# Will this change to a Trainium2 kernel pass its check?

The kernel runs 3 model parts in a row (beit, dsv2, gptneo) on the 8 cores of one Trainium2 chip. It is written with Tile and Bass and kept as a source tree under src/, which a build step joins into one file. The check builds it, runs it in the instruction-level simulator with the race detector on, and compares the outputs with a reference. The source before the change passes.

## The change

~~~diff
--- a/src/beit/attention.py
+++ b/src/beit/attention.py
@@ -18,7 +18,7 @@
         softmax.rows(env, p[:], s[:])
         for r in range(TT):
             nc.tensor.transpose(turned[:, h, r, :], p[:, r * 128 : (r + 1) * 128], env.k["eye"])
-        env.evac.copy(pT[:, h], turned[:, h])
+        nc.scalar.copy(pT[:, h], turned[:, h])
     mix = env.ps.take(SMALL, (128,))
     for h in range(HEADS):
         lanes = slice(h * DH, (h + 1) * DH)
--- a/src/common/consts.py
+++ b/src/common/consts.py
@@ -1,8 +1,8 @@
 from src.common.arena import Buf
 from src.common.types import ALU, AX, BF, F32, P
-COLS = {"eye": P, "flip": P, "turn": P, "mask": P, "ones": P, "fold": 16}
+COLS = {"eye": P, "flip": P, "turn": P, "mask": P, "ones": P, "fold": 16, "twin": P, "twin_turn": P}
 NEVER = -(2.0**100)
-BUFS = [Buf("const.all", (sum(COLS.values()),), BF, "start", "end"), Buf("const.wide", (P + 1,), F32, "start", "neo.attention"), Buf("const.power", (16,), F32, "start", "end")]
+BUFS = [Buf("const.all", (sum(COLS.values()),), BF, "start", "end"), Buf("const.wide", (P + 1,), F32, "start", "neo.attention")]
 class Consts:
     def __init__(self, nc, arena):
         self.all, self.start, at = arena["const.all"], {}, 0
@@ -17,11 +17,12 @@
         nc.gpsimd.memset(self["ones"], 1.0)
         for c in range(0, P, 32):
             nc.gpsimd.tensor_copy(self["turn"][:, c : c + 32], self["eye"][:, c ^ 32 : (c ^ 32) + 32])
+        for n, half in (("twin", 64), ("twin_turn", 64)):
+            for c in (0, half):
+                nc.gpsimd.tensor_copy(self[n][:, c : c + half], self["turn" if n == "twin_turn" else "eye"][:, :half])
         wide = arena["const.wide"]
         nc.gpsimd.tensor_copy(wide[:, :P], self["eye"])
         nc.gpsimd.memset(wide[:, P:], 1.0)
-        self.power = arena["const.power"]
-        nc.gpsimd.memset(self.power[:], -0.5)
         self.eye32, self.ones32 = wide[:, :P], wide[:, P:]
         with nc.allow_low_precision("sums of one 1 and zeros"):
             nc.vector.tensor_reduce(self["fold"], self["eye"].rearrange("p (r t) -> p t r", t=16), axis=AX.X, op=ALU.add)
--- a/src/common/norms.py
+++ b/src/common/norms.py
@@ -2,9 +2,10 @@
 from src.common.matmul import accumulate
 from src.common.types import ACT, ALU, BF, F32
 CHUNK = 512
-def rsqrt(env, v, n):
-    out = env.small.tile([128, n], F32, name="rsqrt")
-    env.nc.gpsimd.tensor_tensor(out[:], v, env.k.power[:, :n], ALU.pow)
+def rsqrt(env, v, shape, scale=1.0, eps=0.0):
+    out = env.small.tile([128, *shape], F32, name="rsqrt")
+    env.nc.scalar.activation(out[:], v, ACT.Ln, bias=eps, scale=scale)
+    env.nc.scalar.activation(out[:], out[:], ACT.Exp, scale=-0.5)
     return out
 def rows_mean_rstd(env, tiles, width, eps):
     nc, n = env.nc, width // CHUNK
@@ -14,9 +15,7 @@
         for c in range(n):
             nc.vector.bn_stats(out=parts[:, c, :], in_=x[:, c * CHUNK : (c + 1) * CHUNK])
         nc.vector.bn_aggr(out=both[:, i, :], in_=parts[:])
-    v = env.small.tile([128, len(tiles)], F32, name="var")
-    nc.vector.tensor_scalar(v[:], both[:, :, 1], eps, None, ALU.add)
-    r = rsqrt(env, v[:], len(tiles))
+    r = rsqrt(env, both[:, :, 1], (len(tiles),), eps=eps)
     return [(both[:, i, 0:1], r[:, i : i + 1]) for i in range(len(tiles))]
 def column_sums(env, x):
     _, blocks, n = x.shape
@@ -27,12 +26,10 @@
     sq = env.small.tile([128, *x.shape[1:]], BF, name="squares")
     env.nc.scalar.activation(sq[:], x, ACT.Square)
     return sq[:]
+def load_tables(env):
+    env.nc.scalar.preload_act_table_set("natural_log_exp_and_others")
 def columns_rms(env, x, count, eps):
-    n = x.shape[2]
-    ps = column_sums(env, squares(env, x))
-    v = env.small.tile([128, n], F32, name="meansq")
-    env.nc.vector.tensor_scalar(v[:], ps[:], 1.0 / count, eps, ALU.mult, ALU.add)
-    return rsqrt(env, v[:], n)
+    return rsqrt(env, column_sums(env, squares(env, x))[:], x.shape[2:], 1.0 / count, eps)
 def columns_layer_norm(env, out, x, bf, count, eps, gain, bias):
     nc, (_, blocks, n) = env.nc, x.shape
     over = lambda t: t[:].unsqueeze(1).to_broadcast([128, blocks, n])
--- a/src/dsv2/config.py
+++ b/src/dsv2/config.py
@@ -2,7 +2,6 @@
 T, D, HALF = 384, 2048, 1024
 HEADS, NOPE, ROPE, DV, LORA = 2, 128, 64, 128, 512
 QW, KVW, LIFTW = HEADS * (NOPE + ROPE), LORA + ROPE, HEADS * (NOPE + DV)
-KVX = LORA + 4 * ROPE
 EXPERT, SHARED = 704, 176
 HID = EXPERT + SHARED
 TT, KH, KT, KL, MT = T // 128, HALF // 128, D // 128, LORA // 128, 7
--- a/src/dsv2/fold.py
+++ b/src/dsv2/fold.py
@@ -1,31 +1,16 @@
 from src.common.banks import TURN
 from src.common.types import ALU, BF
-from src.dsv2.config import HEADS, KH, LORA, NOPE, OWN, ROPE, T, TT
+from src.dsv2.config import HEADS, KH, NOPE, OWN, ROPE, T, TT
 def run(env):
     nc, sb = env.nc, env.sb
-    env.vec.turn("dsv2")
-    add = lambda out, lo, hi: nc.gpsimd.tensor_tensor(out, lo, hi, ALU.add)
-    twice = lambda ap, n: ap.unsqueeze(1).to_broadcast([128, 2, n])
-    raw, out = sb["dsv2.w_kv"], sb["dsv2.wf_kv"]
-    for j in range(KH):
-        lo, hi = scaled(env, raw, j)
-        add(out[:, j, :LORA], lo[:, :LORA], hi[:, :LORA])
-        key, swapped = (out[:, j, c : c + 2 * ROPE].rearrange("p (h c) -> p h c", h=2) for c in (LORA, LORA + 2 * ROPE))
-        add(key, twice(lo[:, LORA:], ROPE), twice(hi[:, LORA:], ROPE))
-        for c in (0, 32):
-            other = slice(LORA + 32 - c, LORA + 64 - c)
-            add(swapped[:, :, c : c + 32], twice(lo[:, other], 32), twice(hi[:, other], 32))
     raw, out = sb["dsv2.w_q"], sb["dsv2.wf_q"]
     for j in range(KH):
-        lo, hi = (half.rearrange("p (h c) -> p h c", h=HEADS) for half in scaled(env, raw, j))
+        nc.scalar.mul(raw[:, 1, j, :], raw[:, 1, j, :], env.vec("dsv2.g_a", KH + j))
+        lo, hi = (raw[:, half, j, :].rearrange("p (h c) -> p h c", h=HEADS) for half in (0, 1))
         for part in (slice(0, NOPE), slice(NOPE, NOPE + ROPE)):
             at, n = HEADS * part.start, HEADS * (part.stop - part.start)
-            add(out[:, j, at : at + n].rearrange("p (h c) -> p h c", h=HEADS), lo[:, :, part], hi[:, :, part])
-def scaled(env, raw, j):
-    for half in (0, 1):
-        w = raw[:, half, j, :]
-        env.nc.vector.tensor_scalar(w, w, env.vec("dsv2.g_a", half * KH + j), None, ALU.mult)
-        yield w
+            to = out[:, j, at : at + n].rearrange("p (h c) -> p h c", h=HEADS)
+            nc.vector.scalar_tensor_tensor(to, lo[:, :, part], env.vec("dsv2.g_a", j), hi[:, :, part], ALU.mult, ALU.add)
 def tables(env):
     nc, sb = env.nc, env.sb
     nc.vector.memset(sb["dsv2.gate_mixed"][64:, :], 1.0)
--- a/src/dsv2/hand.py
+++ b/src/dsv2/hand.py
@@ -1,24 +1,46 @@
 from src.common import norms
 from src.common.banks import SMALL
 from src.common.matmul import accumulate
-from src.common.types import ALU, F32, SHARE
-from src.dsv2.config import EPS, HALF, KH, KL, KVX, LORA
+from src.common.types import ALU, BF, F32, SHARE
+from src.dsv2.config import EPS, HALF, KH, KL, LORA, ROPE
+KEY, NORM = KL, KL + 1
+BLOCKS = KL + 3
 def run(env, a):
-    nc, sb, w = env.nc, env.sb, env.sb["dsv2.wf_kv"]
-    y, h, out = sb["beit.yT"][:, a + 1], sb["dsv2.hT_own"][:, a], sb["dsv2.latT_own"][:, a]
-    over = lambda t, n: t[:].unsqueeze(1).to_broadcast([128, n, SHARE])
-    nc.vector.tensor_tensor(h, y, over(norms.columns_rms(env, y, HALF, EPS), KH), ALU.mult)
-    env.ex.gather(sb["dsv2.hT"][:, a], h, "R p j t -> S p R j t")
-    ps = env.ps.take(SMALL, (KVX // 128, SHARE))
-    for m in range(KVX // 128):
-        accumulate(nc, ps[:, m, :], [(w[:, j, m * 128 : (m + 1) * 128], h[:, j, :]) for j in range(KH)])
-    own = slice(a * SHARE, (a + 1) * SHARE)
+    nc, sb, w = env.nc, env.sb, env.sb["dsv2.w_kv"]
+    y, out = sb["beit.yT"][:, a + 1], sb["dsv2.latT_own"][:, a]
+    over = lambda t, n: t.unsqueeze(1).to_broadcast([128, n, SHARE])
+    env.ex.gather(sb["dsv2.hT"][:, a], y, "R p j t -> S p R j t")
+    h = env.small.tile([128, 2, KH, SHARE], BF, name="gained")
+    for half in (0, 1):
+        gain = env.vec("dsv2.g_a")[:, half * KH : (half + 1) * KH].unsqueeze(2).to_broadcast([128, KH, SHARE])
+        nc.vector.tensor_tensor(h[:, half], y, gain, ALU.mult)
+    ps = env.ps.take(SMALL, (KL + 1, SHARE))
+    product = lambda out, cols: accumulate(nc, out, [(w[:, half, j, cols], h[:, half, j, :]) for half in (0, 1) for j in range(KH)])
+    for m in range(KL):
+        product(ps[:, m, :], slice(m * 128, (m + 1) * 128))
+    product(ps[:ROPE, KEY, :], slice(LORA, LORA + ROPE))
+    v = env.small.tile([128, 2, SHARE], F32, name="both_v")
+    nc.vector.tensor_scalar(v[:, 0], norms.column_sums(env, norms.squares(env, y))[:], 1.0 / HALF, EPS, ALU.mult, ALU.add)
+    key = env.small.tile([128, SHARE], BF, name="key")
+    nc.vector.tensor_copy(key[:ROPE], ps[:ROPE, KEY, :])
+    mean = env.small.tile([128, SHARE], F32, name="mean_lat")
+    nc.vector.tensor_scalar(mean[:], norms.column_sums(env, norms.squares(env, ps[:, :KL]))[:], 1.0 / LORA, None, ALU.mult)
+    nc.vector.scalar_tensor_tensor(v[:, 1], v[:, 0], EPS, mean[:], ALU.mult, ALU.add)
+    r = norms.rsqrt(env, v[:], (2, SHARE))
+    lat = env.small.tile([128, KL, SHARE], F32, name="lat")
+    nc.vector.tensor_tensor(lat[:], ps[:, :KL], over(r[:, 1], KL), ALU.mult)
+    nc.vector.tensor_tensor(out[:, :KL], lat[:], env.vec.spread("dsv2.g_c", SHARE), ALU.mult)
+    turn_key(env, out[:, KEY], key, r[:, 0], a)
+    nc.vector.tensor_copy(out[:, NORM], r[:, 0])
+    nc.vector.tensor_tensor(out[:, NORM + 1], r[:, 0], out[:, NORM], ALU.subtract)
+    env.ex.gather(sb["dsv2.latT"][:, a], out, "R p j t -> S p R j t")
+def turn_key(env, out, key, r, a):
+    nc, own = env.nc, slice(a * SHARE, (a + 1) * SHARE)
+    ps = env.ps.take(SMALL, (2, SHARE))
     turn = env.small.tile([128, 2, SHARE], F32, name="turn")
-    for i, table in enumerate(("cos", "sin")):
-        nc.vector.tensor_tensor(turn[:, i], ps[:, KL + i], sb[f"dsv2.{table}_ownT"][:, own], ALU.mult)
-    nc.vector.tensor_tensor(out[:, KL], turn[:, 0], turn[:, 1], ALU.add)
-    lat = env.small.tile([128, KL, SHARE], F32, name="lat")
-    nc.vector.tensor_tensor(lat[:], ps[:, :KL], over(norms.columns_rms(env, ps[:, :KL], LORA, EPS), KL), ALU.mult)
-    nc.vector.tensor_tensor(out[:, :KL], lat[:], env.vec.spread("dsv2.g_c", SHARE), ALU.mult)
-    env.ex.gather(sb["dsv2.latT"][:, a], out, "R p j t -> S p R j t")
+    for i, (table, angles) in enumerate((("twin", "cos"), ("twin_turn", "sin"))):
+        nc.tensor.matmul(ps[:, i, :], lhsT=env.k[table][:ROPE], rhs=key[:ROPE], start=True, stop=True)
+        nc.vector.tensor_tensor(turn[:, i], ps[:, i], env.sb[f"dsv2.{angles}_ownT"][:, own], ALU.mult)
+    nc.vector.tensor_tensor(turn[:, 0], turn[:, 0], turn[:, 1], ALU.add)
+    nc.vector.tensor_tensor(out, turn[:, 0], r, ALU.mult)
 
--- a/src/dsv2/lift.py
+++ b/src/dsv2/lift.py
@@ -1,12 +1,13 @@
 from src.common.banks import WIDE
 from src.common.matmul import accumulate
 from src.dsv2.config import DV, HEADS, KL
+from src.dsv2.hand import KEY
 def run(env, a):
     nc, sb, flat = env.nc, env.sb, env.sb["dsv2.lat_flat"]
     here, lat = slice(a * 128, (a + 1) * 128), sb["dsv2.latT"][:, a]
     w = sb["dsv2.w_lift"][:].rearrange("p j (h c) -> p j h c", h=HEADS)
     nc.vector.tensor_copy(flat[:].rearrange("p j (r t) -> p r j t", r=8), lat[:, :, :KL, :])
-    nc.scalar.copy(sb["dsv2.k_rotT"][:, here].rearrange("p (r t) -> p r t", r=8), lat[:, :, KL, :])
+    nc.scalar.copy(sb["dsv2.k_rotT"][:, here].rearrange("p (r t) -> p r t", r=8), lat[:, :, KEY, :])
     ps = env.ps.take(WIDE, (HEADS, 128))
     for h in range(HEADS):
         accumulate(nc, ps[:, h, :], [(w[:, j, h, :DV], flat[:, j, :]) for j in range(KL)])
--- a/src/dsv2/plan.py
+++ b/src/dsv2/plan.py
@@ -2,22 +2,22 @@
 from src.common.arena import Buf
 from src.common.stream import Load
 from src.common.types import BF, F32, SHARE
-from src.dsv2.config import D, EXPERT, HEADS, HID, KH, KL, KT, KVW, KVX, LIFTW, MT, OWN, QW, SHARED, T, TT, VECTORS
+from src.dsv2.hand import BLOCKS
+from src.dsv2.config import D, EXPERT, HEADS, HID, KH, KL, KT, KVW, LIFTW, MT, OWN, QW, SHARED, T, TT, VECTORS
 BUFS = [
     *vectors.bufs("dsv2", VECTORS, "dsv2.experts"),
     Buf("dsv2.w_q", (2, KH, QW), BF, "start", "dsv2.fold"),
-    Buf("dsv2.w_kv", (2, KH, KVW), BF, "start", "dsv2.fold"),
+    Buf("dsv2.w_kv", (2, KH, KVW), BF, "start", "beit.ffn"),
     Buf("dsv2.wf_q", (KH, QW), BF, "dsv2.fold", "dsv2.attention"),
-    Buf("dsv2.wf_kv", (KH, KVX), BF, "dsv2.fold", "beit.ffn"),
     *(Buf(f"dsv2.{n}", (TT, 32), BF, "start", "dsv2.fold") for n in ("cos", "sin")),
     *(Buf(f"dsv2.{n}_own", (32,), BF, "start", "dsv2.fold", OWN) for n in ("cos", "sin")),
     Buf("dsv2.wide", (TT, 128), BF, "dsv2.fold", "dsv2.fold"),
     *(Buf(f"dsv2.{n}T", (T,), BF, "dsv2.fold", "dsv2.attention") for n in ("cos", "sin")),
     *(Buf(f"dsv2.{n}_ownT", (OWN,), BF, "dsv2.fold", "beit.ffn") for n in ("cos", "sin")),
-    Buf("dsv2.hT_own", (TT, KH, SHARE), BF, "beit.ffn", "dsv2.attention"),
-    Buf("dsv2.latT_own", (TT, KL + 1, SHARE), BF, "beit.ffn", "dsv2.attention"),
+    Buf("dsv2.latT_own", (TT, BLOCKS, SHARE), BF, "beit.ffn", "dsv2.attention"),
     Buf("dsv2.qT", (HEADS, T), BF, "dsv2.attention", "dsv2.attention"),
     Buf("dsv2.q_raw", (128,), BF, "dsv2.attention", "dsv2.attention"),
+    Buf("dsv2.q_norm", (128,), F32, "dsv2.attention", "dsv2.attention"),
     Buf("dsv2.q_sin", (128,), F32, "dsv2.attention", "dsv2.attention"),
     Buf("dsv2.q_rotT", (T,), BF, "dsv2.attention", "dsv2.attention"),
     Buf("dsv2.w_lift", (KL, LIFTW), BF, "start", "dsv2.attention"),
@@ -42,7 +42,7 @@
     Buf("dsv2.yT", (TT, KT, SHARE), BF, "dsv2.experts", "end"),
     Buf("dsv2.y_rows", (D,), BF, "dsv2.experts", "end", SHARE),
     Buf("dsv2.hT", (TT, 8, KH, SHARE), BF, "beit.qkv", "dsv2.attention"),
-    Buf("dsv2.latT", (TT, 8, KL + 1, SHARE), BF, "beit.qkv", "dsv2.attention"),
+    Buf("dsv2.latT", (TT, 8, BLOCKS, SHARE), BF, "beit.qkv", "dsv2.attention"),
     Buf("dsv2.parts", (TT, D), BF, "dsv2.attention", "end"),
     Buf("dsv2.h2T_all", (TT, 8, KT, SHARE), BF, "dsv2.attention", "dsv2.experts"),
 ]
--- a/src/dsv2/query.py
+++ b/src/dsv2/query.py
@@ -2,18 +2,20 @@
 from src.common.matmul import accumulate
 from src.common.types import ALU
 from src.dsv2.config import HEADS, KH
+from src.dsv2.hand import NORM
 def run(env, a):
     nc, sb, w = env.nc, env.sb, env.sb["dsv2.wf_q"]
-    here, acts, raw = slice(a * 128, (a + 1) * 128), sb["dsv2.hT"][:, a], sb["dsv2.q_raw"]
+    here, acts, raw, norm = slice(a * 128, (a + 1) * 128), sb["dsv2.hT"][:, a], sb["dsv2.q_raw"], sb["dsv2.q_norm"]
     ps = env.ps.take(WIDE, (HEADS + 1, 128))
     for m in (HEADS, 0, 1):
         accumulate(nc, ps[:, m, :], [(w[:, j, m * 128 : (m + 1) * 128], acts[:, :, j, :]) for j in range(KH)])
-        if m == HEADS:
-            nc.scalar.copy(raw[:], ps[:, m, :])
+    parts = sb["dsv2.latT"][:, a]
+    nc.vector.tensor_tensor(norm[:].rearrange("p (r t) -> p r t", r=8), parts[:, :, NORM, :], parts[:, :, NORM + 1, :], ALU.add)
+    nc.vector.tensor_tensor(raw[:], ps[:, HEADS, :], norm[:], ALU.mult)
     turned = env.ps.take(SMALL, (128,))
     nc.tensor.matmul(turned[:], lhsT=env.k["turn"], rhs=raw[:], start=True, stop=True)
-    nc.scalar.copy(sb["dsv2.qT"][:, :, here], ps[:, :HEADS, :])
+    nc.vector.tensor_tensor(sb["dsv2.qT"][:, :, here], ps[:, :HEADS, :], norm[:].unsqueeze(1).to_broadcast([128, HEADS, 128]), ALU.mult)
+    nc.vector.tensor_tensor(raw[:], raw[:], sb["dsv2.cosT"][:, here], ALU.mult)
     nc.vector.tensor_tensor(sb["dsv2.q_sin"][:], turned[:], sb["dsv2.sinT"][:, here], ALU.mult)
-    nc.vector.tensor_tensor(raw[:], raw[:], sb["dsv2.cosT"][:, here], ALU.mult)
     nc.vector.tensor_tensor(sb["dsv2.q_rotT"][:, here], sb["dsv2.q_sin"][:], raw[:], ALU.add)
 
--- a/src/schedule.py
+++ b/src/schedule.py
@@ -5,6 +5,7 @@
 from src.beit import plan as beit_plan
 from src.beit import project as beit_project
 from src.beit import qkv as beit_qkv
+from src.common import norms
 from src.common.types import BF
 from src.dsv2 import attention as dsv2_attention
 from src.dsv2 import experts as dsv2_experts
@@ -29,6 +30,7 @@
 def first_half(env):
     env.phase("start")
     env.load_own([*beit_plan.own_loads(env), *dsv2_plan.own_loads(env)])
+    norms.load_tables(env)
     env.phase("beit.norm")
     beit_norm.run(env)
     beit_norm.own(env)
@@ -41,7 +43,9 @@
         steps = [(A, 1), (A, 2), (P, 1), (A, 3), (P, 2), (A, 0), (P, 3)]
         for stage, t in steps:
             stage(env, t)
+        env.tc.no_sync_barrier()
         env.phase("dsv2.fold")
+        env.vec.turn("dsv2")
         dsv2_fold.tables(env)
         dsv2_fold.run(env)
         env.phase("beit.ffn")
~~~

## Review

The diff makes src/common/norms.py call rsqrt on a PSUM sum; PSUM columns of ps were squared there before the diff too. The temporaries come from env.small. What do column_sums and the callers of rsqrt in this file look like before the change, and which pools do they draw from?

~~~text
$ cat -n src/common/norms.py | sed -n '1,60p'
1	from src.common.banks import SMALL
2	from src.common.matmul import accumulate
3	from src.common.types import ACT, ALU, BF, F32
4	CHUNK = 512
5	def rsqrt(env, v, n):
6	    out = env.small.tile([128, n], F32, name="rsqrt")
7	    env.nc.gpsimd.tensor_tensor(out[:], v, env.k.power[:, :n], ALU.pow)
8	    return out
9	def rows_mean_rstd(env, tiles, width, eps):
10	    nc, n = env.nc, width // CHUNK
11	    both = env.small.tile([128, len(tiles), 2], F32, name="both")
12	    for i, x in enumerate(tiles):
13	        parts = env.small.tile([128, n, 6], F32, name="parts")
14	        for c in range(n):
15	            nc.vector.bn_stats(out=parts[:, c, :], in_=x[:, c * CHUNK : (c + 1) * CHUNK])
16	        nc.vector.bn_aggr(out=both[:, i, :], in_=parts[:])
17	    v = env.small.tile([128, len(tiles)], F32, name="var")
18	    nc.vector.tensor_scalar(v[:], both[:, :, 1], eps, None, ALU.add)
19	    r = rsqrt(env, v[:], len(tiles))
20	    return [(both[:, i, 0:1], r[:, i : i + 1]) for i in range(len(tiles))]
21	def column_sums(env, x):
22	    _, blocks, n = x.shape
23	    ps = env.ps.take(SMALL, (n,))
24	    accumulate(env.nc, ps[:], [(env.k["ones"], x[:, j, :]) for j in range(blocks)])
25	    return ps
26	def squares(env, x):
27	    sq = env.small.tile([128, *x.shape[1:]], BF, name="squares")
28	    env.nc.scalar.activation(sq[:], x, ACT.Square)
29	    return sq[:]
30	def columns_rms(env, x, count, eps):
31	    n = x.shape[2]
32	    ps = column_sums(env, squares(env, x))
33	    v = env.small.tile([128, n], F32, name="meansq")
34	    env.nc.vector.tensor_scalar(v[:], ps[:], 1.0 / count, eps, ALU.mult, ALU.add)
35	    return rsqrt(env, v[:], n)
36	def columns_layer_norm(env, out, x, bf, count, eps, gain, bias):
37	    nc, (_, blocks, n) = env.nc, x.shape
38	    over = lambda t: t[:].unsqueeze(1).to_broadcast([128, blocks, n])
39	    mean = env.small.tile([128, n], F32, name="mean")
40	    nc.vector.tensor_scalar(mean[:], column_sums(env, bf)[:], 1.0 / count, None, ALU.mult)
41	    c = env.small.tile([128, blocks, n], F32, name="centered")
42	    nc.vector.tensor_tensor(c[:], x, over(mean), ALU.subtract)
43	    rstd = columns_rms(env, c[:], count, eps)
44	    nc.vector.tensor_tensor(c[:], c[:], over(rstd), ALU.mult)
45	    nc.vector.tensor_tensor(c[:], c[:], gain, ALU.mult)
46	    nc.vector.tensor_tensor(out, c[:], bias, ALU.add)
~~~

Lines 21 to 29 show that column_sums takes a SMALL PSUM tile and squares an env.small tile. In the new hand.py, ps from SMALL is still read for lat after two more SMALL takes. First hazard: a SMALL slot reused too early. How does src/common/banks.py, imported at line 1, rotate the slots?

~~~text
$ cat -n src/common/banks.py | sed -n '1,50p'
1	from src.common.types import F32, P
2	BANK = 2048
3	WIDE = (0, 1, 2, 3)
4	TURN = (4, 5)
5	SMALL = (6, 7)
6	class Banks:
7	    def __init__(self, pool):
8	        self.pool, self.count, self.turn = pool, 0, {}
9	    def take(self, ring, shape, dtype=F32, rows=P):
10	        i = self.turn.get(ring, 0)
11	        self.turn[ring] = (i + 1) % len(ring)
12	        self.count += 1
13	        label = f"bank{ring[i]}_{self.count}"
14	        return self.pool.tile([rows, *shape], dtype, name=label, tag=label, offset=ring[i] * BANK)
~~~

Lines 5 and 9 to 14 of banks.py show that SMALL alternates between banks 6 and 7 and that each tile has its own tag and a fixed offset, so the third take in hand.py lands on the bank of ps. How does the pool in lib/ treat a fixed offset over an earlier tile?

~~~text
$ grep -rnE 'offset.*tag|tag.*offset|def release|def _release|def tile\(|overlap|[Dd]eadlock' lib/concourse
(library or docs, not printed)
~~~

The lines of lib/concourse/tile_scheduler.py from 119 to 169 show a deadlock exception for parked work, and not when a slot at a fixed offset is given back, so that part stays open. What do the pages in docs/ say about a tile slot, its release and a later read of the earlier tile?

~~~text
$ grep -rnE 'offset=|releas.*(tile|slot)|(tile|slot).*releas|last (use|read|access)|stale' docs
(library or docs, not printed)
~~~

Line 48 of docs/trainium-docs/programming-models/02-tile.md says that tiles placed by hand are allowed to overlap and that a first write on shared bytes waits, and line 246 makes a release depend on each accessor. What follows at line 48 for an earlier tile that is read later than that write?

~~~text
$ cat -n docs/trainium-docs/programming-models/02-tile.md | sed -n '44,90p'
(library or docs, not printed)
~~~

Lines 48 and 62 of that page show that an overlapping first write waits for the last use of the earlier tile, and that a single instruction reading one tile while writing a different one on those bytes ends the compile in a deadlock. From the src/schedule.py hunks: where does hand run, what precedes it, and is env.ps there the Banks object?

~~~text
$ cat -n src/schedule.py | sed -n '1,75p'
1	from src.beit import attention as beit_attention
2	from src.beit import ffn as beit_ffn
3	from src.beit import finish as beit_finish
4	from src.beit import norm as beit_norm
5	from src.beit import plan as beit_plan
6	from src.beit import project as beit_project
7	from src.beit import qkv as beit_qkv
8	from src.common.types import BF
9	from src.dsv2 import attention as dsv2_attention
10	from src.dsv2 import experts as dsv2_experts
11	from src.dsv2 import finish as dsv2_finish
12	from src.dsv2 import fold as dsv2_fold
13	from src.dsv2 import hand as dsv2_hand
14	from src.dsv2 import lift as dsv2_lift
15	from src.dsv2 import plan as dsv2_plan
16	from src.dsv2 import project as dsv2_project
17	from src.dsv2 import query as dsv2_query
18	from src.gptneo import attention as neo_attention
19	from src.gptneo import cache as neo_cache
20	from src.gptneo import finish as neo_finish
21	from src.gptneo import norm as neo_norm
22	from src.gptneo import plan as neo_plan
23	from src.gptneo import project as neo_project
24	from src.gptneo import qkv as neo_qkv
25	PHASES = [
26	    "start", "beit.norm", "beit.qkv", "beit.attention", "dsv2.fold", "beit.ffn", "dsv2.attention", "beit.output",
27	    "neo.cache", "dsv2.experts", "neo.attention", "end",
28	]
29	def first_half(env):
30	    env.phase("start")
31	    env.load_own([*beit_plan.own_loads(env), *dsv2_plan.own_loads(env)])
32	    env.phase("beit.norm")
33	    beit_norm.run(env)
34	    beit_norm.own(env)
35	    env.phase("beit.qkv")
36	    with env.ex.open("beit", [env.sb[n] for n in (*beit_plan.LANDING, *dsv2_plan.HANDED)], 18):
37	        beit_qkv.run(env)
38	        env.tc.no_sync_barrier()
39	        env.phase("beit.attention")
40	        A, P, U, D, F = beit_attention.run, beit_project.run, beit_ffn.up, beit_ffn.down, beit_finish.run
41	        steps = [(A, 1), (A, 2), (P, 1), (A, 3), (P, 2), (A, 0), (P, 3)]
42	        for stage, t in steps:
43	            stage(env, t)
44	        env.phase("dsv2.fold")
45	        dsv2_fold.tables(env)
46	        dsv2_fold.run(env)
47	        env.phase("beit.ffn")
48	        H = lambda env, t: dsv2_hand.run(env, t - 1)
49	        steps = [(U, 1), (D, 1), (P, 0), (U, 2), (D, 2), (U, 3), (F, 1), (H, 1), (D, 3), (U, 0), (F, 2), (H, 2), (D, 0), (F, 3), (H, 3), (F, 0)]
50	        for stage, t in steps:
51	            stage(env, t)
52	def second_half(env):
53	    env.phase("dsv2.attention")
54	    env.landing["beit_rows"] = env.nc.dram_tensor("beit_rows", [8, 64, 1024], BF)
55	    env.landing["dsv2_rows"] = env.nc.dram_tensor("dsv2_rows", [3, 8, 16, 2048], BF)
56	    landing = [*(env.sb[n] for n in (*dsv2_plan.LANDING, *neo_plan.LANDING)), *env.landing.values()]
57	    with env.ex.open("dsv2", landing, 16):
58	        Q, L, A, P, N = dsv2_query.run, dsv2_lift.run, dsv2_attention.run, dsv2_project.run, dsv2_project.norm
59	        steps = [(Q, 0), (L, 0), (A, 0), (P, 0), (Q, 1), (L, 1), (A, 1), (P, 1), (N, 0), (Q, 2), (L, 2), (A, 2), (P, 2), (N, 1), (N, 2)]
60	        for stage, a in steps:
61	            stage(env, a)
62	        env.phase("beit.output")
63	        beit_finish.output(env)
64	        env.phase("neo.cache")
65	        neo_cache.run(env)
66	        env.phase("dsv2.experts")
67	        U, D, F = dsv2_experts.up, dsv2_experts.down, dsv2_finish.run
68	        U(env, 0), D(env, 0), U(env, 2), D(env, 2)
69	        F(env, 0)
70	        U(env, 1, range(0, 4))
71	        neo_norm.run(env)
72	        U(env, 1, range(4, 7))
73	        env.phase("neo.attention")
74	        neo_qkv.run(env)
75	        F(env, 2)
~~~

The third SMALL take in the new hand.py is a likely cycle. Which lines of src/ build env.ps, take SMALL banks, or define spread and gather, and could any of them put another SMALL take between the first and third one?

~~~text
$ grep -rnE 'Banks\(|ps\.take\(|self\.(ps|small|vec|ex|tc) =|ps=|small=|def (spread|gather|turn|__call__)|hand\.run|dsv2_hand|tile_pool|psum_pool|priority' src
src/main.py:25:        env.ps = Banks(stack.enter_context(tc.psum_pool(name="banks", bufs=1)))
src/gptneo/project.py:7:        ps = env.ps.take(WIDE, (512,), rows=B)
src/gptneo/finish.py:9:        turned = env.ps.take(TURN, (1024,), BF, B)
src/gptneo/finish.py:17:        ps = env.ps.take(WIDE, (512,), rows=B)
src/gptneo/attention.py:9:    sT = env.ps.take(SMALL, (PAIRS,))
src/gptneo/attention.py:14:    s = env.ps.take(SMALL, (PAST + 1,), rows=PAIRS)
src/gptneo/attention.py:20:    pT = env.ps.take(SMALL, (2, PAIRS))
src/gptneo/attention.py:25:    mix = env.ps.take(SMALL, (PAIRS,))
src/gptneo/cache.py:8:            ps = env.ps.take(TURN, (8, PAST), BF)
src/gptneo/qkv.py:6:    ps = env.ps.take(SMALL, (3, PAIRS))
src/schedule.py:13:from src.dsv2 import hand as dsv2_hand
src/schedule.py:48:        H = lambda env, t: dsv2_hand.run(env, t - 1)
src/common/reduce.py:4:    ps = env.ps.take(SMALL, (blocks, SHARE))
src/common/vectors.py:23:    def turn(self, layer):
src/common/vectors.py:25:        ps = env.ps.take(TURN, (n,), BF)
src/common/vectors.py:28:    def __call__(self, name, j=None):
src/common/vectors.py:32:    def spread(self, name, count):
src/common/env.py:5:        self.sb = self.ps = self.ex = self.k = self.vec = self.small = self.evac = self.stream = None
src/common/exchange.py:10:        with self.tc.high_priority():
src/common/exchange.py:13:    def gather(self, dst, src, pattern):
src/common/exchange.py:20:        self.context = exchange.tc.collective(replica_groups=ALL, shared_outs=landing, sems=count, stream=name)
src/common/norms.py:23:    ps = env.ps.take(SMALL, (n,))
src/beit/norm.py:12:        ps = env.ps.take(WIDE, (T,), BF)
src/beit/norm.py:18:    ps = env.ps.take(TURN, (KT, OWN), BF)
src/beit/project.py:10:    ps = env.ps.take(SMALL, (KT, SHARE))
src/beit/finish.py:15:    ps = env.ps.take(TURN, (D,), BF, OWN)
src/beit/attention.py:9:    turned = env.ps.take(TURN, (HEADS, TT, 128), BF)
src/beit/attention.py:12:        s = env.ps.take(WIDE, (T,))
src/beit/attention.py:22:    mix = env.ps.take(SMALL, (128,))
src/beit/ffn.py:8:    ps = env.ps.take(WIDE, (MT, 128))
src/beit/ffn.py:15:        ps = env.ps.take(WIDE, (512,))
src/beit/qkv.py:8:        ps = env.ps.take(WIDE, (T,))
src/beit/qkv.py:14:    ps = env.ps.take(WIDE, (TT, 128))
src/dsv2/experts.py:11:        ps = env.ps.take(WIDE, (2, 128))
src/dsv2/experts.py:24:        ps = env.ps.take(WIDE, (512,))
src/dsv2/query.py:8:    ps = env.ps.take(WIDE, (HEADS + 1, 128))
src/dsv2/query.py:13:    turned = env.ps.take(SMALL, (128,))
src/dsv2/hand.py:12:    ps = env.ps.take(SMALL, (KVX // 128, SHARE))
src/dsv2/project.py:9:        ps = env.ps.take(WIDE, (512,))
src/dsv2/fold.py:34:        ps = env.ps.take(TURN, (T,), BF)
(48 lines in all)
~~~

The list shows env.ps as one Banks object in src/main.py line 25 and no SMALL take in vectors.py or exchange.py; norms.py line 23 takes SMALL for each sum. Hand runs under beit.ffn at schedule.py lines 48 to 51. How does src/main.py set up env.small and the arena?

~~~text
$ cat -n src/main.py | sed -n '1,60p'
1	from contextlib import ExitStack
2	from src import schedule
3	from src.beit import config as beit_config
4	from src.beit import plan as beit_plan
5	from src.common import consts
6	from src.common.arena import Arena
7	from src.common.banks import Banks
8	from src.common.env import Env
9	from src.common.evac import Evac
10	from src.common.exchange import Exchange
11	from src.common.stream import Stream
12	from src.common.vectors import Vectors
13	from src.dsv2 import config as dsv2_config
14	from src.dsv2 import plan as dsv2_plan
15	from src.gptneo import config as neo_config
16	from src.gptneo import plan as neo_plan
17	def input_shard_spec():
18	    return {**beit_config.SPEC, **dsv2_config.SPEC, **neo_config.SPEC}
19	def tile_stack_beit_dsv2_gptneo_kernel(tc, ins, outs):
20	    bufs = [*consts.BUFS, *beit_plan.BUFS, *dsv2_plan.BUFS, *neo_plan.BUFS]
21	    with ExitStack() as stack:
22	        env = Env(tc, ins, outs)
23	        env.sb = Arena(stack.enter_context(tc.sbuf_pool(name="arena", bufs=1)), bufs, schedule.PHASES)
24	        env.small = stack.enter_context(tc.sbuf_pool(name="small", bufs=2))
25	        env.ps = Banks(stack.enter_context(tc.psum_pool(name="banks", bufs=1)))
26	        env.ex, env.evac = Exchange(tc), Evac(tc.nc)
27	        env.vec = Vectors(env, {"beit": beit_config.VECTORS, "dsv2": dsv2_config.VECTORS, "neo": neo_config.VECTORS})
28	        env.stream = Stream(env, [*beit_plan.loads(env), *dsv2_plan.loads(env), *neo_plan.loads(env)])
29	        env.k = consts.Consts(tc.nc, env.sb)
30	        schedule.run(env)
~~~

Second hazard: the longer dsv2.w_kv lifetime, the wider const.all and the wider latT may overflow SBUF or share bytes with live buffers before any scheduling. From the Buf import in consts.py, how does src/common/arena.py place buffers by phase, and does it wait or refuse?

~~~text
$ cat -n src/common/arena.py | sed -n '1,60p'
1	from typing import NamedTuple
2	from src.common.types import F32, P
3	ALIGN = 64
4	class Buf(NamedTuple):
5	    name: str
6	    shape: tuple
7	    dtype: object
8	    first: str
9	    last: str
10	    rows: int = P
11	    @property
12	    def bytes(self):
13	        n = 4 if self.dtype == F32 else 2
14	        for s in self.shape:
15	            n *= s
16	        return -(-n // ALIGN) * ALIGN
17	def place(bufs, stages):
18	    at = {name: i for i, name in enumerate(stages)}
19	    spans = {b.name: (at[b.first], at[b.last]) for b in bufs}
20	    assert len(spans) == len(bufs), "two buffers of one name"
21	    offsets, done = {}, []
22	    for b in sorted(bufs, key=lambda b: (-b.bytes, b.name)):
23	        lo, hi = spans[b.name]
24	        assert lo <= hi, b.name
25	        taken = sorted((offsets[o.name], offsets[o.name] + o.bytes) for o in done if spans[o.name][0] <= hi and lo <= spans[o.name][1])
26	        spot = 0
27	        for start, end in taken:
28	            if spot + b.bytes <= start:
29	                break
30	            spot = max(spot, end)
31	        offsets[b.name] = spot
32	        done.append(b)
33	    return offsets, max(offsets[b.name] + b.bytes for b in bufs)
34	class Arena:
35	    def __init__(self, pool, bufs, stages):
36	        self.pool, self.bufs, self.made = pool, {b.name: b for b in bufs}, {}
37	        self.offsets, self.used = place(bufs, stages)
38	        self.at, self.now = {name: i for i, name in enumerate(stages)}, 0
39	    def __getitem__(self, name):
40	        b = self.bufs[name]
41	        assert self.at[b.first] <= self.now <= self.at[b.last], f"{name} used outside {b.first}..{b.last}"
42	        if name not in self.made:
43	            label = name.replace(".", "_")
44	            self.made[name] = self.pool.tile([b.rows, *b.shape], b.dtype, name=label, tag=label, offset=self.offsets[name])
45	        return self.made[name]
~~~

Third hazard: the moved vec.turn call and the new uses of vec(name) without an index in hand.py. The grep put turn, the call and spread at src/common/vectors.py lines 23 to 32. Do they take SMALL banks, and would a call without j give a usable access pattern?

~~~text
$ cat -n src/common/vectors.py | sed -n '1,45p'
1	from src.common.arena import Buf
2	from src.common.banks import TURN
3	from src.common.stream import Load
4	from src.common.types import BF, F32
5	def bufs(layer, columns, last):
6	    n = sum(c[2] for c in columns)
7	    return [Buf(f"{layer}.vec_rows", (128,), BF, "start", last, n), Buf(f"{layer}.vec", (n,), F32, "start", last)]
8	def loads(layer, columns, ins):
9	    out, at = [], 0
10	    for _, source, n in columns:
11	        out.append(Load(f"{layer}.vec_rows", lambda tile, at=at, n=n: tile[at : at + n], ins[source][:].rearrange("(j p) -> j p", p=128)))
12	        at += n
13	    return out
14	class Vectors:
15	    def __init__(self, env, layers):
16	        self.env, self.start, self.count = env, {}, {}
17	        for layer, columns in layers.items():
18	            at = 0
19	            for name, _, n in columns:
20	                self.start[f"{layer}.{name}"] = (layer, at, n)
21	                at += n
22	            self.count[layer] = at
23	    def turn(self, layer):
24	        env, n = self.env, self.count[layer]
25	        ps = env.ps.take(TURN, (n,), BF)
26	        env.nc.tensor.transpose(ps[:], env.sb[f"{layer}.vec_rows"][:], env.k["eye"][:n, :n])
27	        env.nc.vector.tensor_copy(env.sb[f"{layer}.vec"][:], ps[:])
28	    def __call__(self, name, j=None):
29	        layer, at, n = self.start[name]
30	        tile = self.env.sb[f"{layer}.vec"]
31	        return tile[:, at : at + n] if j is None else tile[:, at + j : at + j + 1]
32	    def spread(self, name, count):
33	        n = self.start[name][2]
34	        return self(name).unsqueeze(2).to_broadcast([128, n, count])
~~~

vectors.py line 25 uses TURN, and lines 28 to 31 give a slice without j; arena.py line 44 takes each tile from the pool at the offset worked out in line 37, and the SBUF total was not summed, so SBUF size stays open. Fourth hazard: a refusal before scheduling. Does lib/concourse/bass.py define preload_act_table_set, and how does it treat a plain number as activation bias, as in the new rsqrt?

~~~text
$ grep -rnE 'def preload_act_table_set|isinstance\(bias|bias: .*float|natural_log_exp_and_others|const_aps\.(get|scalar|tensor)|def no_sync_barrier' lib/concourse
(library or docs, not printed)
~~~

Fifth hazard: lift.py, query.py and plan.py now import KEY, NORM and BLOCKS from hand.py, and the kernel is joined into one file. Does src/build.py keep a namespace for each module and accept the import of plain names between modules?

~~~text
$ grep -rnE . src/build.py
1:"""Joins the modules under src/ into the graded kernel file: python src/build.py [output file].
3:The modules import each other as usual, by full path: "from src.common.arena import place", "from src.common import arena".
4:The walk starts at src/main.py. In the joined file each module's top-level names get the module's path as a prefix, so two
5:modules may use the same name. Not supported: "import *", imports of src modules inside a function, look-ups of a
6:module's names by string (globals(), getattr on a module), assignments to another module's names.
7:"""
8:import ast
9:import json
10:import sys
11:from pathlib import Path
13:SRC = Path(__file__).resolve().parent
14:NAME = (SRC / "NAME").read_text().strip()
15:FUNCS = (ast.FunctionDef, ast.AsyncFunctionDef, ast.Lambda)
16:COMPS = (ast.ListComp, ast.SetComp, ast.DictComp, ast.GeneratorExp)
19:def path_of(module):
20:    return SRC.parent / (module.replace(".", "/") + ".py")
23:def bound(nodes):
24:    """Names that these statements bind in their own scope."""
25:    out, todo = set(), list(nodes)
26:    while todo:
27:        n = todo.pop()
28:        if isinstance(n, (ast.FunctionDef, ast.AsyncFunctionDef, ast.ClassDef)):
29:            out.add(n.name)
30:        elif isinstance(n, (ast.Import, ast.ImportFrom)):
31:            out |= {(a.asname or a.name).split(".")[0] for a in n.names}
32:        elif isinstance(n, COMPS):
33:            todo += [x for x in ast.walk(n) if isinstance(x, ast.NamedExpr)]
34:        elif not isinstance(n, ast.Lambda):
35:            if isinstance(n, ast.Name) and not isinstance(n.ctx, ast.Load):
36:                out.add(n.id)
37:            if isinstance(n, (ast.ExceptHandler, ast.MatchAs, ast.MatchStar)) and n.name:
38:                out.add(n.name)
39:            todo += ast.iter_child_nodes(n)
40:    return out
43:class Module:
44:    def __init__(self, name):
45:        self.name, self.text = name, path_of(name).read_text()
46:        self.tree = ast.parse(self.text, str(path_of(name)))
47:        self.prefix = "" if name == "src.main" else name.removeprefix("src.").replace(".", "_") + "__"
48:        self.names, self.modules, self.drop, self.edits, self.strong, self.futures = {}, {}, [], [], set(), []
(182 lines in all)
~~~

The stubs type the activation bias as access pattern or float and list preload_act_table_set and no_sync_barrier; build.py lines 3 to 5 prefix each module's names. These lines did not show how a float bias is lowered, and SBUF size was not summed, so both stay open. Does the cycle on the SMALL bank in hand.py decide the run?

## Verdict

1. The change delays the normalisation in hand.py: ps is taken from SMALL, then column_sums is called for y and again for ps[:, :KL], and only afterwards does lat read ps.
2. SMALL is (6, 7) (banks.py line 5), and take alternates (lines 10 to 14). norms.py line 23 takes SMALL for each sum. So ps has bank X, the sum of y the other bank, and the latent sum bank X again. vectors.py takes no SMALL bank in between.
3. In the old hand.py one columns_rms call, hence one SMALL take, lay between the take of ps and its last read, so two banks sufficed.
4. The Tile page says that a first write on shared bytes waits for the last use of the earlier tile. The latent sum's matmul therefore waits for the lat multiply that reads ps. That multiply needs r, r needs v[:, 1], v[:, 1] needs mean, and mean reads the latent sum. The waits form a cycle within each hand step.
5. The vectors hazard is closed by vectors.py lines 25 and 28 to 31, and the imported names by build.py lines 3 to 5. Open: the SBUF total (arena.py lines 17 to 33 place by lifetime, the sum was not worked out), how a float bias is lowered, and the race and value effects of the other hunks. None would remove the cycle; a refusal or memory overflow first is weighed as less likely.
6. The likely outcome is that the scheduler stops with a deadlock.

Forecast: deadlock.

## The check

~~~text
tile_stack_beit_dsv2_gptneo.py: 41 modules, 1095 lines
E   concourse.bass_interp.DeadlockException: Deadlock detected!
E   Tile dsv2_w_down_1711 (needed by I-3646, InstRemoteWaitInc from src/common/stream.py:24) is waiting for a slot of tag 'dsv2_w_down' (without tag= or offset=, a tile's tag is its name) of pool 'arena' (bufs=1); live tiles on the bytes of that tag's free slots: beit_base_m_595, dsv2_w_kv_144.
E   Tile neo_w_o_2272 (needed by I-3655, InstRemoteWaitInc from src/common/stream.py:24) is waiting for a slot of tag 'neo_w_o' (without tag= or offset=, a tile's tag is its name) of pool 'arena' (bufs=1); live tiles on the bytes of that tag's free slots: dsv2_w_o_147.
E   Tile neo_w_q_2268 (needed by I-3651, InstRemoteWaitInc from src/common/stream.py:24) is waiting for a slot of tag 'neo_w_q' (without tag= or offset=, a tile's tag is its name) of pool 'arena' (bufs=1); live tiles on the bytes of that tag's free slots: dsv2_hT_330, dsv2_wf_q_933.
E   Tile neo_w_v_2270 (needed by I-3653, InstRemoteWaitInc from src/common/stream.py:24) is waiting for a slot of tag 'neo_w_v' (without tag= or offset=, a tile's tag is its name) of pool 'arena' (bufs=1); live tiles on the bytes of that tag's free slots: dsv2_latT_331, dsv2_wf_q_933.
E   Tile bank7_57_1327 (needed by I-1328, InstMatmult from src/common/matmul.py:4) is waiting for a slot of tag 'bank7_57' (without tag= or offset=, a tile's tag is its name) of pool 'banks' (bufs=1); live tiles on the bytes of that tag's free slots: bank7_55_1228.
E   Tile neo_v_past_2271 (needed by I-3654, InstRemoteWaitInc from src/common/stream.py:24) is waiting for a slot of tag 'neo_v_past' (without tag= or offset=, a tile's tag is its name) of pool 'arena' (bufs=1); live tiles on the bytes of that tag's free slots: neo_k_past_1712.
E   If tiles on the same bytes must be live at the same time, give one of them other bytes, for example with offset= or a larger ring window.
Core 0 deadlocked waiting for tile slot dsv2_w_down_1711 (space=SB, bytes=3670016, tag=Some("dsv2_w_down_arena_95")) in I-3646
Core 0 deadlocked waiting for tile slot neo_w_o_2272 (space=SB, bytes=1048576, tag=Some("neo_w_o_arena_95")) in I-3655
Core 0 deadlocked waiting for tile slot neo_w_q_2268 (space=SB, bytes=1048576, tag=Some("neo_w_q_arena_95")) in I-3651
Core 0 deadlocked waiting for tile slot neo_w_v_2270 (space=SB, bytes=1048576, tag=Some("neo_w_v_arena_95")) in I-3653
Core 0 deadlocked waiting for tile slot bank7_57_1327 (space=PSUM, bytes=262144, tag=Some("bank7_57_banks_101")) in I-1328
Core 0 deadlocked waiting for tile slot neo_v_past_2271 (space=SB, bytes=1048576, tag=Some("neo_v_past_arena_95")) in I-3654
(cores stuck: [0]; every core's waits and its program are in check.log)
1 failed
~~~

## Finding the cause

bank7_57, first written in src/common/matmul.py line 4, waits for a bank still held by bank7_55, and other arena tiles wait as well. Which takes in the changed src/dsv2/hand.py lie between the take of ps and its last read?

~~~text
$ cat -n src/dsv2/hand.py | sed -n '1,46p'
1	from src.common import norms
2	from src.common.banks import SMALL
3	from src.common.matmul import accumulate
4	from src.common.types import ALU, BF, F32, SHARE
5	from src.dsv2.config import EPS, HALF, KH, KL, LORA, ROPE
6	KEY, NORM = KL, KL + 1
7	BLOCKS = KL + 3
8	def run(env, a):
9	    nc, sb, w = env.nc, env.sb, env.sb["dsv2.w_kv"]
10	    y, out = sb["beit.yT"][:, a + 1], sb["dsv2.latT_own"][:, a]
11	    over = lambda t, n: t.unsqueeze(1).to_broadcast([128, n, SHARE])
12	    env.ex.gather(sb["dsv2.hT"][:, a], y, "R p j t -> S p R j t")
13	    h = env.small.tile([128, 2, KH, SHARE], BF, name="gained")
14	    for half in (0, 1):
15	        gain = env.vec("dsv2.g_a")[:, half * KH : (half + 1) * KH].unsqueeze(2).to_broadcast([128, KH, SHARE])
16	        nc.vector.tensor_tensor(h[:, half], y, gain, ALU.mult)
17	    ps = env.ps.take(SMALL, (KL + 1, SHARE))
18	    product = lambda out, cols: accumulate(nc, out, [(w[:, half, j, cols], h[:, half, j, :]) for half in (0, 1) for j in range(KH)])
19	    for m in range(KL):
20	        product(ps[:, m, :], slice(m * 128, (m + 1) * 128))
21	    product(ps[:ROPE, KEY, :], slice(LORA, LORA + ROPE))
22	    v = env.small.tile([128, 2, SHARE], F32, name="both_v")
23	    nc.vector.tensor_scalar(v[:, 0], norms.column_sums(env, norms.squares(env, y))[:], 1.0 / HALF, EPS, ALU.mult, ALU.add)
24	    key = env.small.tile([128, SHARE], BF, name="key")
25	    nc.vector.tensor_copy(key[:ROPE], ps[:ROPE, KEY, :])
26	    mean = env.small.tile([128, SHARE], F32, name="mean_lat")
27	    nc.vector.tensor_scalar(mean[:], norms.column_sums(env, norms.squares(env, ps[:, :KL]))[:], 1.0 / LORA, None, ALU.mult)
28	    nc.vector.scalar_tensor_tensor(v[:, 1], v[:, 0], EPS, mean[:], ALU.mult, ALU.add)
29	    r = norms.rsqrt(env, v[:], (2, SHARE))
30	    lat = env.small.tile([128, KL, SHARE], F32, name="lat")
31	    nc.vector.tensor_tensor(lat[:], ps[:, :KL], over(r[:, 1], KL), ALU.mult)
32	    nc.vector.tensor_tensor(out[:, :KL], lat[:], env.vec.spread("dsv2.g_c", SHARE), ALU.mult)
33	    turn_key(env, out[:, KEY], key, r[:, 0], a)
34	    nc.vector.tensor_copy(out[:, NORM], r[:, 0])
35	    nc.vector.tensor_tensor(out[:, NORM + 1], r[:, 0], out[:, NORM], ALU.subtract)
36	    env.ex.gather(sb["dsv2.latT"][:, a], out, "R p j t -> S p R j t")
37	def turn_key(env, out, key, r, a):
38	    nc, own = env.nc, slice(a * SHARE, (a + 1) * SHARE)
39	    ps = env.ps.take(SMALL, (2, SHARE))
40	    turn = env.small.tile([128, 2, SHARE], F32, name="turn")
41	    for i, (table, angles) in enumerate((("twin", "cos"), ("twin_turn", "sin"))):
42	        nc.tensor.matmul(ps[:, i, :], lhsT=env.k[table][:ROPE], rhs=key[:ROPE], start=True, stop=True)
43	        nc.vector.tensor_tensor(turn[:, i], ps[:, i], env.sb[f"dsv2.{angles}_ownT"][:, own], ALU.mult)
44	    nc.vector.tensor_tensor(turn[:, 0], turn[:, 0], turn[:, 1], ALU.add)
45	    nc.vector.tensor_tensor(out, turn[:, 0], r, ALU.mult)
~~~

The message names bank7_55, bank7_57 and I-1328 but gives no caller in hand.py. Does check.log show which instructions wait, and which source lines they come from?

~~~text
$ grep -rnE 'bank7_55|bank7_57|bank6_56|src/dsv2/hand.py' check.log
5:Core 0, ins I-1332, InstTensorScalarPtr from src/dsv2/hand.py:27 deadlocked waiting for instruction I-1331, InstMatmult from src/common/matmul.py:4 to complete in instruction I-1332
6:Core 0, ins I-1333, InstTensorScalarPtr from src/dsv2/hand.py:28 deadlocked waiting for instruction I-1332, InstTensorScalarPtr from src/dsv2/hand.py:27 to complete in instruction I-1333
7:Core 0, ins I-1335, InstActivation from src/common/norms.py:7 deadlocked waiting for instruction I-1333, InstTensorScalarPtr from src/dsv2/hand.py:28 to complete in instruction I-1335
9:Core 0, ins I-1338, InstTensorTensor from src/dsv2/hand.py:31 deadlocked waiting for instruction I-1336, InstActivation from src/common/norms.py:8 to complete in instruction I-1338
10:Core 0, ins I-1339, InstTensorTensor from src/dsv2/hand.py:32 deadlocked waiting for instruction I-1338, InstTensorTensor from src/dsv2/hand.py:31 to complete in instruction I-1339
11:Core 0, ins I-1347, InstTensorTensor from src/dsv2/hand.py:45 deadlocked waiting for instruction I-1336, InstActivation from src/common/norms.py:8 to complete in instruction I-1347
12:Core 0, ins I-1348, InstTensorCopy from src/dsv2/hand.py:34 deadlocked waiting for instruction I-1336, InstActivation from src/common/norms.py:8 to complete in instruction I-1348
13:Core 0, ins I-1349, InstTensorTensor from src/dsv2/hand.py:35 deadlocked waiting for instruction I-1336, InstActivation from src/common/norms.py:8 to complete in instruction I-1349
14:Core 0, ins I-1349, InstTensorTensor from src/dsv2/hand.py:35 deadlocked waiting for instruction I-1348, InstTensorCopy from src/dsv2/hand.py:34 to complete in instruction I-1349
15:Core 0, ins I-1350, InstRemoteDMABroadcastHostgenTriggerAnt from src/common/exchange.py:11 deadlocked waiting for instruction I-1347, InstTensorTensor from src/dsv2/hand.py:45 to complete in instruction I-1350
16:Core 0, ins I-1350, InstRemoteDMABroadcastHostgenTriggerAnt from src/common/exchange.py:11 deadlocked waiting for instruction I-1349, InstTensorTensor from src/dsv2/hand.py:35 to complete in instruction I-1350
17:Core 0, ins I-1350, InstRemoteDMABroadcastHostgenTriggerAnt from src/common/exchange.py:11 deadlocked waiting for instruction I-1348, InstTensorCopy from src/dsv2/hand.py:34 to complete in instruction I-1350
18:Core 0, ins I-1350, InstRemoteDMABroadcastHostgenTriggerAnt from src/common/exchange.py:11 deadlocked waiting for instruction I-1339, InstTensorTensor from src/dsv2/hand.py:32 to complete in instruction I-1350
63:Core 0, ins I-1418, InstTensorTensor from src/dsv2/hand.py:16 deadlocked waiting for instruction I-1414, InstTensorTensor from src/beit/finish.py:10 to complete in instruction I-1418
64:Core 0, ins I-1419, InstTensorTensor from src/dsv2/hand.py:16 deadlocked waiting for instruction I-1414, InstTensorTensor from src/beit/finish.py:10 to complete in instruction I-1419
[cut]
~~~

hand.py lines 17, 23 and 27 show the takes of ps, of the y sum and of the latent sum, and line 31 the last read of ps; check.log lines 5 to 9 show the chain from line 27 to line 31. Does moving the y sum ahead of ps free the ring?

The message has bank7_57, first written by matmul I-1328, waiting for bank 7 while bank7_55 is live. SMALL holds banks 6 and 7 in turn (banks.py lines 5 and 10 to 14). In hand.py the change takes ps at line 17, the y sum at line 23 and the latent sum at line 27; the third take returns to the bank of ps. ps is still read at line 31. That multiply waits for the activations at norms.py lines 7 and 8, these for line 28, that for line 27, and line 27 for matmul I-1331 (check.log lines 5 to 9), likely a later matmul of the sum whose first one, I-1328, waits for the bank. The change set it off by placing the y sum of line 23 between the take of ps and the latent sum. The tiles of the arena named in the message likely wait behind this cycle.

~~~diff
--- a/src/dsv2/hand.py
+++ b/src/dsv2/hand.py
@@ -14,13 +14,13 @@
     for half in (0, 1):
         gain = env.vec("dsv2.g_a")[:, half * KH : (half + 1) * KH].unsqueeze(2).to_broadcast([128, KH, SHARE])
         nc.vector.tensor_tensor(h[:, half], y, gain, ALU.mult)
+    v = env.small.tile([128, 2, SHARE], F32, name="both_v")
+    nc.vector.tensor_scalar(v[:, 0], norms.column_sums(env, norms.squares(env, y))[:], 1.0 / HALF, EPS, ALU.mult, ALU.add)
     ps = env.ps.take(SMALL, (KL + 1, SHARE))
     product = lambda out, cols: accumulate(nc, out, [(w[:, half, j, cols], h[:, half, j, :]) for half in (0, 1) for j in range(KH)])
     for m in range(KL):
         product(ps[:, m, :], slice(m * 128, (m + 1) * 128))
     product(ps[:ROPE, KEY, :], slice(LORA, LORA + ROPE))
-    v = env.small.tile([128, 2, SHARE], F32, name="both_v")
-    nc.vector.tensor_scalar(v[:, 0], norms.column_sums(env, norms.squares(env, y))[:], 1.0 / HALF, EPS, ALU.mult, ALU.add)
     key = env.small.tile([128, SHARE], BF, name="key")
     nc.vector.tensor_copy(key[:ROPE], ps[:ROPE, KEY, :])
     mean = env.small.tile([128, SHARE], F32, name="mean_lat")
~~~

The y sum then takes one SMALL bank, ps the other, the latent sum the first again, and turn_key the bank of ps after its last read at the lat multiply. The build likely orders the kernel and the check likely passes; the races and values of the other hunks have not been seen in a run.

~~~text
tile_stack_beit_dsv2_gptneo.py: 41 modules, 1095 lines
Relative error of output 0 in the simulator: 3.418e-03
Relative error of output 1 in the simulator: 5.861e-03
Relative error of output 2 in the simulator: 6.507e-03
1 passed
~~~

The fix was run again with one part left out at a time (lines of the changed kernel):
- src/dsv2/hand.py:17: needed; without it: E   NameError: name 'v' is not defined
- src/dsv2/hand.py:22: needed; without it: E   concourse.bass_interp.DeadlockException: Deadlock detected!

## Why

The changed src/dsv2/hand.py takes ps from SMALL, whose banks 6 and 7 banks.py hands out in turn. The y sum takes the other bank, and the latent sum the bank of ps again. The multiply into lat still reads ps and needs the latent sum through mean, v and r, so that sum's first matmul and the multiply wait on each other. Tile's scheduler stopped the build, with bank7_57 waiting for live bank7_55. Moving the y sum ahead of the take of ps made the check pass; with its removal from the old place left out, a deadlock came back.

In these runs of hand.py, one further SMALL take between the take of ps and its last read held, while two, the second feeding that read, deadlocked.

Read before the verdict: src/common/norms.py:1-60, src/common/banks.py:1-50, docs/trainium-docs/programming-models/02-tile.md:44-90, src/schedule.py:1-75, src/main.py:1-60, src/common/arena.py:1-60, src/common/vectors.py:1-45.
